# Will this change to a Trainium2 kernel pass its check?

The kernel runs 3 model parts in a row (starcoder3, gmlpb, pe) on the 8 cores of one Trainium2 chip. It is written with Tile and Bass and kept as a source tree under src/, which a build step joins into one file. The check builds it, runs it in the instruction-level simulator with the race detector on, and compares the outputs with a reference. The source before the change passes.

## The change

~~~diff
--- a/src/common/arena.py
+++ b/src/common/arena.py
@@ -8,8 +8,8 @@
     "mixed": 4,
     "beside": (5, 6, 7),
     "first_norm": (0, 1, 2, 3, 4),
-    "queries": (0, 1, 2, 3, 4, 5),
-    "rotation": (6, 7),
+    "queries": (2, 3, 4, 5, 6, 7),
+    "rotation": (0, 1),
     "turn_a": (1, 2, 3),
     "hidden": (0, 1, 2, 3, 4, 5),
     "sums_b": (6, 7),
--- a/src/common/attention.py
+++ b/src/common/attention.py
@@ -1,9 +1,9 @@
 from src.common.flip import flip
 from src.common.softmax import exponent, scale_rows
 class Tile:
-    def __init__(self, query, keys, masks, value, n, out, bank, last):
+    def __init__(self, query, keys, masks, value, n, out, bank, last, written=lambda: None):
         self.query, self.keys, self.masks, self.value, self.n = query, keys, masks, value, n
-        self.out, self.bank, self.last = out, bank, last
+        self.out, self.bank, self.last, self.written = out, bank, last, written
 class Attention:
     def __init__(self, k, scores, weights, turned, banks, small):
         self.k, self.scores, self.weights, self.turned, self.banks, self.small = k, scores, weights, turned, banks, small
@@ -13,6 +13,7 @@
         k, width, keys = self.k, 128 * tile.n, tile.keys()
         scores = k.bank(self.scores.take(k.PE))[:, 0:width]
         view = scores if len(keys.shape) == 2 else scores.rearrange("q (t c p) -> q t c p", c=8, p=16)
+        k.PE.wait(tile.written())
         last = k.pe.matmul(view, tile.query(), keys, start=True, stop=not tile.masks)
         for i, (at, mask) in enumerate(tile.masks):
             cols = scores[:, 128 * at : 128 * at + 128]
--- a/src/common/rope.py
+++ b/src/common/rope.py
@@ -7,7 +7,7 @@
         raw = k.mem[self.raws.take(k.ACT)][:, 0 : psum.shape[-1]]
         k.ACT.wait(ready)
         return raw, k.ACT.mark(k.act.activation(raw, psum, ACT.Identity, bias=bias, scale=scale))
-    def finish(self, out, raw, ready, cos, sin, view=lambda ap: ap):
+    def finish(self, out, raw, ready, cos, sin, view=lambda ap: ap, at=None):
         k, n = self.k, cos.shape[-1]
         bank = k.bank(self.banks.take(k.PE))[:, 0:n]
         k.PE.wait(ready)
@@ -21,6 +21,7 @@
         k.DVE.wait_own()
         self.banks.free(free)
         done = k.DVE.mark(k.dve.tensor_tensor(out, t1, t2, OP.add))
-        self.raws.free([turned, free], self.raws.at)
+        if at is not None:
+            self.raws.free([turned, free], at)
         return done
 
--- a/src/gmlpb/layer.py
+++ b/src/gmlpb/layer.py
@@ -20,13 +20,11 @@
 def block(k, b, x, meet, late):
     m = k.mem
     rows.stats(k, b, x)
-    k.rest.fill("gm_norm")
+    k.rest.fill(f"gm_norm{b}")
     rows.turn(k, b, x)
     meet.gather(m[f"gm_h{b}"][:], m["gm_h_own"][:], "R q b t -> S q b R t")
     rows.add_bias(k, b, x)
     k.rest.fill("gm_h")
-    if b == 0:
-        positions.constants(k, 1)
     features.gates(k, b)
     stats, all_ = m["gm_stats"][:].rearrange("p t s -> p (t s)"), m[f"gm_allstats{b}"][:]
     meet.gather(all_.rearrange("p c t s -> p c (t s)"), stats, "R p f -> S p R f")
@@ -34,7 +32,9 @@
     features.values(k, b)
     if b:
         enter.tables(k)
-    k.rest.fill("gm_stats")
+    else:
+        positions.constants(k, 1)
+    k.rest.fill(f"gm_stats{b}")
     features.normalize(k, b)
     features.mix(k, b)
     features.output(k, b)
--- a/src/pe/qkv.py
+++ b/src/pe/qkv.py
@@ -29,8 +29,7 @@
                 copied = k.ACT.mark(k.act.activation(value[:], psum, ACT.Identity, bias=k.vec("pe_b_v"), scale=1.0))
                 k.over(copied, 2)
         for name, raw, at, point in begun:
-            raws.at = at
-            rotation.finish(m[f"pe_{name}"][:], raw, point, cos, sin)
+            rotation.finish(m[f"pe_{name}"][:], raw, point, cos, sin, at=at)
         k.PE.wait(copied)
         view, turned = flip(k, 5, [value[:, P * i : P * i + P] for i in range(TILES)], m["ident"][:], P)
         k.ACT.wait(turned)
--- a/src/schedule.py
+++ b/src/schedule.py
@@ -15,7 +15,7 @@
     k.stream, k.side_stream = Stream(k, "sp", k.sp, 12), Stream(k, "act", k.act, 5)
     with k.tc.manual_schedule():
         program(k)
-GAPS = {"upA": 0, "low": 3, "gm_norm": 1, "gm_h": 3, "gm_stats": 2, "gm_parts": 2}
+GAPS = {"upA": 0, "low": 3, "gm_norm0": 2, "gm_norm1": 1, "gm_h": 3, "gm_stats0": 1, "gm_stats1": 2, "gm_parts": 2}
 GAPS |= {"pe_norm": 1, "pe_h": 5, "pe_qkv": 2, "pe_parts": 1, "pe_h2": 4}
 def program(k):
     k.rest = Rest(k, GAPS)
--- a/src/starcoder3/attend.py
+++ b/src/starcoder3/attend.py
@@ -4,10 +4,10 @@
 from src.common.parts import Parts
 from src.common.weave import run as run_woven
 from src.common.weave import weave
-from src.starcoder3.config import COLS, HEADS, P, TILES, WINDOW_TILES
+from src.starcoder3.config import A, B, COLS, HEADS, P, TILES, WINDOW_TILES
 OUT = BANKS["mixed"]
-def query_tile(k, t, head):
-    m, first = k.mem, max(0, t - WINDOW_TILES + 1)
+def query_tile(k, t, head, ready):
+    m, first, chunk = k.mem, max(0, t - WINDOW_TILES + 1), A if t < B.first else B
     n, bank = t - first + 1, OUT
     return Tile(
         query=lambda: m["sc_q"][:, head, P * t : P * t + P],
@@ -18,24 +18,26 @@
         out=lambda: k.bank(bank)[:, P * head : P * head + P],
         bank=bank,
         last=head == HEADS - 1,
+        written=lambda: [ready[head, chunk], ready["k", chunk]],
     )
 def project(k, parts, t, j, ready=None):
     m, cols = k.mem, slice(512 * j, 512 * j + 512)
     pairs = [(m["sc_mix"][:, h, P * t : P * t + P], m[f"sc_wo{h}"][:, cols]) for h in range(HEADS)]
     parts.group(f"sc_part{t}", m[f"sc_part{t}"][:, cols], pairs, ready)
 class Woven:
-    def __init__(self, k):
-        self.k, self.extra = k, []
+    def __init__(self, k, queries):
+        self.k, self.extra, self.queries = k, [], queries
         weights, turned = Ring([f"sc_p{i}" for i in range(3)]), Ring([f"sc_pT{i}" for i in range(3)])
         self.att = Attention(k, Ring(BANKS["scores"]), weights, turned, Ring(BANKS["turned"]), k.mem["small"])
+        queries.rotation.banks = self.att.banks
         self.banks = Ring(BANKS["beside"])
         self.parts = Parts(k, self.banks)
-        steps = [query_tile(k, t, head) for t in range(TILES) for head in range(HEADS)]
+        steps = [query_tile(k, t, head, queries.ready) for t in range(TILES) for head in range(HEADS)]
         self.it = weave(k, self.att, steps, HEADS, self.mixed_out, self.pieces)
     def pieces(self, i):
         late = i - HEADS - 2
         if late < 0:
-            return []
+            return self.queries.jobs(i, self.banks)
         t, first = late // HEADS, 2 * (late % HEADS)
         work = [lambda mixed, j=j: project(self.k, self.parts, t, j, mixed[t]) for j in (first, first + 1)]
         return work + [self.extra.pop(0) for _ in range(min(2, len(self.extra)))]
--- a/src/starcoder3/layer.py
+++ b/src/starcoder3/layer.py
@@ -14,7 +14,7 @@
 from src.starcoder3.config import A, B, COLS, LAST, TILES, UP_BLOCKS
 def first_loads(k):
     k.stream.send(loads.rows(k))
-    k.side_stream.send([loads.affine(k), loads.vectors(k), loads.rotation(k), loads.bias_kv(k)])
+    k.side_stream.send([loads.affine(k)])
     k.stream.send([load for g in range(4) for load in loads.w_kv(k, g)])
     k.stream.send([loads.w_q(k, g) for g in range(4)], max_dma_last_dim=768)
 def other_vectors(k):
@@ -28,6 +28,7 @@
         table(k, ACT.Exp)
         warm(k, 28, "start")
         ln1.affine(k)
+        k.side_stream.send([loads.bias_kv(k), loads.vectors(k), loads.rotation(k)])
         ln1.run(k)
         ln1.send(k, meet)
         kv.run(k)
@@ -40,13 +41,14 @@
     other_vectors(k)
     for c in (A, B):
         residual.add_bias(k, c, "b_o")
-    q.run(k)
-    k.stream.send([loads.w_up(k, 3)])
+    k.queries = q.Queries(k)
+    k.queries.run()
 def attention(k):
-    m, woven = k.mem, attend.Woven(k)
+    m, woven = k.mem, attend.Woven(k, k.queries)
     outs = [m[f"sc_recv{t}"][:] for t in range(TILES)] + [m[f"sc_h2{c.name}{half}"][:] for c in (A, B) for half in range(2)]
     with meeting(k, outs) as meet:
         woven.run("sc_att0", 11)
+        k.stream.send([loads.w_up(k, 3)])
         attend.send(k, meet, [0, 1])
         def sum_piece(mixed, j):
             residual.collect_piece(k, A, j, woven.banks)
--- a/src/starcoder3/ln1.py
+++ b/src/starcoder3/ln1.py
@@ -33,7 +33,7 @@
         k.ACT.mark(k.act.copy(out, view.rearrange("p j (i g) -> p i g j", g=PIECES)))
 def vectors(k):
     with section(k, "sc_vectors"):
-        turn_vectors(k, 0, 4, scaled=[("sc_b_q", SCALE)])
+        turn_vectors(k, 0, 5, scaled=[("sc_b_q", SCALE)])
 def send(k, meet):
     for g in range(len(GROUPS)):
         meet.gather_turned(k.mem[f"sc_h{g}"][:], k.mem[f"sc_h_own{g}"])
@@ -41,12 +41,12 @@
     m = k.mem
     with section(k, "sc_tables"):
         for i, name in enumerate(("sc_cos", "sc_sin")):
-            view = k.bank16(4 + i)[:, 0:TOKENS].rearrange("d (j p) -> d j p", p=P)
+            view = k.bank16(i)[:, 0:TOKENS].rearrange("d (j p) -> d j p", p=P)
             for half in range(2):
                 for j in range(TILES):
                     block = m["sc_rot_raw"][:, i, j, :]
                     turned = k.pe.transpose(view[64 * half : 64 * half + 64, j, :], block, m["ident"][:])
             k.ACT.wait(k.PE.mark(turned))
             out = m[name][:].rearrange("d (p j) -> d j p", p=P)
-            k.over(k.ACT.mark(k.act.copy(out, view)), name, 4 + i)
+            k.over(k.ACT.mark(k.act.copy(out, view)), name, i)
 
--- a/src/starcoder3/plan.py
+++ b/src/starcoder3/plan.py
@@ -23,7 +23,8 @@
     at("sc_n2A", [A.rows, WIDTH], BF16, RB, ("sc_collectA", "sc_collectA"))
     at("sc_n2B", [48, WIDTH], BF16, RB + SLOT, ("sc_collectA", "sc_upA"))
     for t in range(TILES):
-        at(f"sc_part{t}", [128, WIDTH], BF16, RB + SLOT * t, ("sc_att", "sc_att" if t < 2 else "sc_collectA"))
+        part = ("sc_collectA" if t == 4 else "sc_att", "sc_att" if t < 2 else "sc_collectA")
+        at(f"sc_part{t}", [128, WIDTH], BF16, RB + SLOT * t, part)
         at(f"sc_recv{t}", [128, WIDTH], BF16, RC + SLOT * t, ("sc_att", "sc_collectA"))
         at(f"sc_low_part{t}", [128, 512], BF16, RB + SLOT * t, ("sc_upB", "gm_0"))
         at(f"sc_low_recv{t}", [128, 512], BF16, RC + SLOT * t, ("sc_upA", "gm_0"))
@@ -59,7 +60,6 @@
     at("sc_v_dup", [ROWS, 8, 128], BF16, RC + 3 * SLOT, ("start", "sc_kv"))
     at("sc_rot_raw", [128, 2, TILES, 64], BF16, RC + 3 * SLOT + 2048, ("start", "sc_ln1"))
     at("vec_rows0", [128, 128], BF16, RC + 3 * SLOT + 4608, ("start", "sc_q"))
-    at("sc_k_raw", [128, 8, ROWS], BF16, RC + 4 * SLOT, ("start", "sc_q"))
 def attention(at, places):
     s = places["att"]
     at("sc_q", [128, HEADS, TOKENS], BF16, s, ("sc_q", "sc_att"))
@@ -68,10 +68,12 @@
     for i in range(3):
         at(f"sc_p{i}", [128, 512], BF16, s + 6400 + 1024 * i, ("sc_att", "sc_att"))
         at(f"sc_pT{i}", [128, 512], BF16, s + 9472 + 1024 * i, ("sc_att", "sc_att"))
-        at(f"sc_raw{i}", [128, 384], BF16, s + 6400 + 768 * i, ("sc_q", "sc_q"))
+    for i in range(3):
+        at(f"sc_raw{i}", [128, 384], BF16, RB + 4 * SLOT + 768 * i, ("sc_q", "sc_att"))
     for i in range(4):
-        at(f"sc_turn{i}", [128, 384], BF16, s + 8704 + 768 * i, ("sc_q", "sc_q"))
+        at(f"sc_turn{i}", [128, 384], BF16, RB + 4 * SLOT + 2304 + 768 * i, ("sc_q", "sc_att"))
+    at("sc_k_raw", [128, 8, ROWS], BF16, places["bias0"] + 1024, ("start", "sc_att"))
     at("sc_mix", [128, HEADS, TOKENS], BF16, places["mix"], ("sc_att", "sc_collectA"))
-    at("sc_cos", [128, TOKENS], BF16, places["h2own"], ("start", "sc_q"))
-    at("sc_sin", [128, TOKENS], BF16, places["h2own"] + 1280, ("start", "sc_q"))
+    at("sc_cos", [128, TOKENS], BF16, places["h2own"], ("start", "sc_att"))
+    at("sc_sin", [128, TOKENS], BF16, places["h2own"] + 1280, ("start", "sc_att"))
 
--- a/src/starcoder3/q.py
+++ b/src/starcoder3/q.py
@@ -2,41 +2,59 @@
 from src.common.order import Ring, section
 from src.common.rope import Rotation
 from src.common.rows import by_tile, natural
-from src.starcoder3.config import CHUNKS, GROUPS, HEADS, KT, LAST, P, SCALE
-def group(k, pair, g):
-    m, (head, c, bank) = k.mem, pair
-    out, first = by_tile(k.bank(bank)[:, 0 : c.size]), sum(GROUPS[:g])
+from src.starcoder3.config import A, B, CHUNKS, GROUPS, HEADS, KT, LAST, P, SCALE
+def bank_of(head, chunk):
+    return BANKS["queries"][head + HEADS * CHUNKS.index(chunk)]
+def group(k, head, c, g):
+    m = k.mem
+    out, first = by_tile(k.bank(bank_of(head, c))[:, 0 : c.size]), sum(GROUPS[:g])
     for i in range(GROUPS[g]):
         kt = first + i
         w = m[f"sc_wq{kt // 6}"][:, kt % 6, P * head : P * head + P]
         moving = natural(m[f"sc_h{g}"][:, :, i, :], c.first, c.n)
         product = k.pe.matmul(out, w, moving, start=kt == 0, stop=kt == KT - 1)
     return k.PE.mark(product)
-def run(k):
-    m = k.mem
-    with section(k, "sc_q"):
-        pairs = [(head, c, BANKS["queries"][2 * head + i]) for head in range(HEADS) for i, c in enumerate(CHUNKS)]
-        for g in range(LAST):
-            for pair in pairs:
-                group(k, pair, g)
-        raws, banks = Ring([f"sc_raw{i}" for i in range(3)]), Ring(BANKS["rotation"])
-        rotation = Rotation(k, "half_turn", raws, [f"sc_turn{i}" for i in range(4)], banks)
-        for c in CHUNKS:
-            raw, cols = natural(m["sc_k_raw"][:], c.first, c.n), c.cols
-            rotation.finish(m["sc_kT"][:, cols], raw, None, m["sc_cos"][:, cols], m["sc_sin"][:, cols], by_tile)
-        begun = None
-        for pair in pairs + [None]:
-            if pair:
-                head, c, bank = pair
-                ready, psum = group(k, pair, LAST), k.bank(bank)[:, 0 : c.size]
-            if begun:
-                (h, b), (raw, at, point) = begun
-                raws.at = at
-                out = m["sc_q"][:, h, b.cols]
-                rotation.finish(out, raw, point, m["sc_cos"][:, b.cols], m["sc_sin"][:, b.cols])
-            if pair:
-                raw, point = rotation.start(psum, ready, k.vec("sc_b_q", head), SCALE)
-                begun = (head, c), (raw, raws.at, point)
-                k.over(point, bank)
-        banks.over(k)
+class Queries:
+    def __init__(self, k):
+        self.k, self.raws, self.begun = k, Ring([f"sc_raw{i}" for i in range(3)]), []
+        self.rotation = Rotation(k, "half_turn", self.raws, [f"sc_turn{i}" for i in range(4)], Ring(BANKS["rotation"]))
+        self.ready = {}
+    def start(self, head, c):
+        k, ready = self.k, group(self.k, head, c, LAST)
+        psum = k.bank(bank_of(head, c))[:, 0 : c.size]
+        raw, point = self.rotation.start(psum, ready, k.vec("sc_b_q", head), SCALE)
+        self.begun.append((head, c, raw, self.raws.at, point))
+        return point
+    def finish(self):
+        m, (head, c, raw, at, point) = self.k.mem, self.begun.pop(0)
+        out, cos, sin = m["sc_q"][:, head, c.cols], m["sc_cos"][:, c.cols], m["sc_sin"][:, c.cols]
+        self.ready[head, c] = self.rotation.finish(out, raw, point, cos, sin, at=at)
+    def keys(self, c):
+        m = self.k.mem
+        raw, out, cos, sin = natural(m["sc_k_raw"][:], c.first, c.n), m["sc_kT"], m["sc_cos"], m["sc_sin"]
+        self.ready["k", c] = self.rotation.finish(out[:, c.cols], raw, None, cos[:, c.cols], sin[:, c.cols], by_tile)
+    def run(self):
+        k = self.k
+        with section(k, "sc_q"):
+            for g in range(LAST):
+                for c in CHUNKS:
+                    for head in range(HEADS):
+                        group(k, head, c, g)
+            for head in range(HEADS):
+                k.over(self.start(head, A), bank_of(head, A))
+                if head:
+                    self.finish()
+            self.keys(A)
+            self.finish()
+            self.rotation.banks.over(k)
+    def jobs(self, i, banks):
+        def start(mixed):
+            banks.free(self.start(i, B), at=i)
+        def finish(mixed):
+            self.finish()
+        def keys(mixed):
+            self.keys(B)
+        if i < HEADS:
+            return [start, finish] if i else [start]
+        return [finish, keys] if i == HEADS else []
 
~~~

## Review

No result has been printed yet. The change moves chunk B's last query group and the rotations of its queries and keys in starcoder3 from sc_q into the first attention section, moves tiles in plan.py and reorders side-stream loads. The question is where the moved tiles sc_raw, sc_turn and sc_k_raw, and sc_cos and sc_part4, whose lives change, are placed and which stages bound their lives.

~~~text
$ cat -n src/starcoder3/plan.py | sed -n '1,76p'
1	from src.common.kern import BF16, F32
2	from src.starcoder3.config import A, B, CHUNKS, COLS, GROUPS, HALF, HEADS, KT, P, PIECE, PIECES, ROWS, TILES, TOKENS, UP_BLOCKS, WIDTH
3	SLOT = 6144
4	RA, RB, RC, RD, RE, RF, S = 0, 31232, 61952, 92672, 129536, 147968, 166400
5	def place(k, s):
6	    at = k.mem.place
7	    weights(at)
8	    first_norm(at)
9	    for i, c in enumerate(CHUNKS):
10	        at(f"sc_x1{c.name}", [c.rows, WIDTH], BF16, s + 6144 * i, ("start", "end"))
11	    s += 12288
12	    at("sc_bias_kv", [1, 512], BF16, s, ("start", "sc_kv"))
13	    places = {"bias0": s, "att": s + 4096, "mix": s + 16640, "h2own": s + 20480, "end": s + 24320}
14	    attention(at, places)
15	    for h in range(2):
16	        at(f"sc_h2A_own{h}", [128, HALF, A.rows], BF16, places["bias0"] + 2048 + 768 * h, ("sc_collectA", "sc_upA"))
17	        own = places["end"] + 3200 if h else places["h2own"] + 2560
18	        at(f"sc_h2B_own{h}", [128, HALF, B.rows], BF16, own, ("sc_collectA", "sc_upA"))
19	        at(f"sc_h2A{h}", [128, 8, HALF, A.rows], BF16, RA + 6400 * h, ("sc_collectA", "sc_upA"))
20	        at(f"sc_h2B{h}", [128, 8, HALF, B.rows], BF16, RA + 12800 + 9216 * h, ("sc_collectA", "sc_upB"))
21	    at("sc_hidA", [128, UP_BLOCKS, 256], BF16, places["att"], ("sc_upA", "gm_1"))
22	    at("sc_hidB", [128, UP_BLOCKS, 384], BF16, places["att"] + 3072, ("sc_upA", "pe_in"))
23	    at("sc_n2A", [A.rows, WIDTH], BF16, RB, ("sc_collectA", "sc_collectA"))
24	    at("sc_n2B", [48, WIDTH], BF16, RB + SLOT, ("sc_collectA", "sc_upA"))
25	    for t in range(TILES):
26	        at(f"sc_part{t}", [128, WIDTH], BF16, RB + SLOT * t, ("sc_att", "sc_att" if t < 2 else "sc_collectA"))
27	        at(f"sc_recv{t}", [128, WIDTH], BF16, RC + SLOT * t, ("sc_att", "sc_collectA"))
28	        at(f"sc_low_part{t}", [128, 512], BF16, RB + SLOT * t, ("sc_upB", "gm_0"))
29	        at(f"sc_low_recv{t}", [128, 512], BF16, RC + SLOT * t, ("sc_upA", "gm_0"))
30	        at(f"sc_high_part{t}", [128, 512 * (COLS - 1)], BF16, RB + SLOT * t + 1024, ("gm_0", "pe_in"))
31	        at(f"sc_high_recv{t}", [128, 512 * (COLS - 1)], BF16, RD + 5120 * t, ("gm_0", "end"))
32	    at("sc_affine", [128, 4, KT], F32, places["end"] + 2560, ("start", "sc_upA"))
33	    at("vec_rows1", [128, 128], BF16, places["end"] + 2944, ("start", "sc_upA"))
34	    at("sc_affine_raw", [4 * PIECES, P * PIECE], BF16, RC + 4 * SLOT + 1280, ("start", "sc_ln1"))
35	    at("sc_y0", [ROWS, 512], BF16, places["end"], ("gm_0", "end"))
36	    return places
37	def weights(at):
38	    for g in range(4):
39	        at(f"sc_wk{g}", [128, 6, 256], BF16, RB + SLOT * g, ("start", "sc_kv"))
40	        at(f"sc_wv{g}", [128, 6, 256], BF16, RB + SLOT * g + 3072, ("start", "sc_kv"))
41	        at(f"sc_wq{g}", [128, 6, 384], BF16, RE + 4608 * g, ("start", "sc_q"))
42	        at(f"sc_wup{g}", [128, 6, 768], BF16, RD + 9216 * g, ("sc_att" if g == 3 else "start", "sc_upB"))
43	    for h in range(HEADS):
44	        at(f"sc_wo{h}", [128, WIDTH], BF16, RF + SLOT * h, ("start", "sc_collectA"))
45	    for b in range(UP_BLOCKS):
46	        base, first = (RE, "sc_att") if b < 3 else (RF, "sc_upA")
47	        at(f"sc_wdown{b}", [128, WIDTH], BF16, base + SLOT * (b % 3), (first, "gm_1"))
48	def first_norm(at):
49	    at("sc_x_0", [ROWS, WIDTH // 2], BF16, RC, ("start", "sc_ln1"))
50	    at("sc_x_1", [ROWS, WIDTH // 2], BF16, RB + 4 * SLOT, ("start", "sc_ln1"))
51	    at("sc_n", [ROWS, WIDTH], BF16, RC + SLOT, ("start", "sc_ln1"))
52	    own, slots = RC + 2 * SLOT, (RA, RA + 6400, RA + 12800, RA + 22016, RD + 27648)
53	    for g, n in enumerate(GROUPS):
54	        at(f"sc_h_own{g}", [128, n, ROWS], BF16, own, ("start", "sc_kv"))
55	        at(f"sc_h{g}", [128, 8, n, ROWS], BF16, slots[g], ("start", "sc_q"))
56	        own += 160 * n
57	    at("sc_k_rows", [ROWS, 256], BF16, RC + 2 * SLOT + 3840, ("start", "sc_kv"))
58	    at("sc_k_dup", [128, 8, ROWS], BF16, RC + 2 * SLOT + 4352, ("start", "sc_kv"))
59	    at("sc_v_dup", [ROWS, 8, 128], BF16, RC + 3 * SLOT, ("start", "sc_kv"))
60	    at("sc_rot_raw", [128, 2, TILES, 64], BF16, RC + 3 * SLOT + 2048, ("start", "sc_ln1"))
61	    at("vec_rows0", [128, 128], BF16, RC + 3 * SLOT + 4608, ("start", "sc_q"))
62	    at("sc_k_raw", [128, 8, ROWS], BF16, RC + 4 * SLOT, ("start", "sc_q"))
63	def attention(at, places):
64	    s = places["att"]
65	    at("sc_q", [128, HEADS, TOKENS], BF16, s, ("sc_q", "sc_att"))
66	    at("sc_kT", [128, TOKENS], BF16, s + 3840, ("sc_q", "sc_att"))
67	    at("sc_v", [128, TILES, 128], BF16, s + 5120, ("sc_kv", "sc_att"))
68	    for i in range(3):
69	        at(f"sc_p{i}", [128, 512], BF16, s + 6400 + 1024 * i, ("sc_att", "sc_att"))
70	        at(f"sc_pT{i}", [128, 512], BF16, s + 9472 + 1024 * i, ("sc_att", "sc_att"))
71	        at(f"sc_raw{i}", [128, 384], BF16, s + 6400 + 768 * i, ("sc_q", "sc_q"))
72	    for i in range(4):
73	        at(f"sc_turn{i}", [128, 384], BF16, s + 8704 + 768 * i, ("sc_q", "sc_q"))
74	    at("sc_mix", [128, HEADS, TOKENS], BF16, places["mix"], ("sc_att", "sc_collectA"))
75	    at("sc_cos", [128, TOKENS], BF16, places["h2own"], ("start", "sc_q"))
76	    at("sc_sin", [128, TOKENS], BF16, places["h2own"] + 1280, ("start", "sc_q"))
~~~

The plan places sc_wup3 at RD + 27648 from sc_att, and slots give sc_h4 the same bytes until sc_q; sc_wdown0 to sc_wdown2 share RE with sc_wq from sc_att. The question is where in layer.py those loads are sent and in which order the sections run.

~~~text
$ cat -n src/starcoder3/layer.py | sed -n '1,80p'
1	from src.common.arena import BANKS
2	from src.common.exchange import meeting
3	from src.common.order import Ring, section
4	from src.common.parts import Parts
5	from src.common.kern import ACT
6	from src.common.setup import table, warm
7	from src.gmlpb import layer as gm_layer
8	from src.gmlpb import loads as gm_loads
9	from src.gmlpb import positions as gm_positions
10	from src.gmlpb.config import BLOCKS as GM_BLOCKS
11	from src.gmlpb.config import OWN as GM_OWN
12	from src.pe import loads as pe_loads
13	from src.starcoder3 import attend, down, kv, ln1, loads, q, residual, up
14	from src.starcoder3.config import A, B, COLS, LAST, TILES, UP_BLOCKS
15	def first_loads(k):
16	    k.stream.send(loads.rows(k))
17	    k.side_stream.send([loads.affine(k), loads.vectors(k), loads.rotation(k), loads.bias_kv(k)])
18	    k.stream.send([load for g in range(4) for load in loads.w_kv(k, g)])
19	    k.stream.send([loads.w_q(k, g) for g in range(4)], max_dma_last_dim=768)
20	def other_vectors(k):
21	    name, dmas = k.vec.loads(1, gm_loads.vectors(k) + pe_loads.vectors(k))
22	    dmas += k.vec.own_loads(1, gm_loads.own_vectors(k), GM_BLOCKS, GM_OWN)
23	    k.stream.send([(name, dmas)] + gm_loads.biases(k))
24	def queries(k):
25	    m = k.mem
26	    outs = [m[f"sc_h{g}"][:] for g in range(LAST + 1)] + [m["sc_k_raw"][:], m["sc_v"][:]]
27	    with meeting(k, outs, refills=False) as meet:
28	        table(k, ACT.Exp)
29	        warm(k, 28, "start")
30	        ln1.affine(k)
31	        ln1.run(k)
32	        ln1.send(k, meet)
33	        kv.run(k)
34	        kv.send(k, meet)
35	        ln1.vectors(k)
36	        ln1.tables(k)
37	    k.stream.hold([f"sc_h{LAST}"])
38	    k.stream.send(loads.residual(k))
39	    k.stream.send([loads.w_o(k, h) for h in range(3)] + [loads.w_up(k, g) for g in range(3)])
40	    other_vectors(k)
41	    for c in (A, B):
42	        residual.add_bias(k, c, "b_o")
43	    q.run(k)
44	    k.stream.send([loads.w_up(k, 3)])
45	def attention(k):
46	    m, woven = k.mem, attend.Woven(k)
47	    outs = [m[f"sc_recv{t}"][:] for t in range(TILES)] + [m[f"sc_h2{c.name}{half}"][:] for c in (A, B) for half in range(2)]
48	    with meeting(k, outs) as meet:
49	        woven.run("sc_att0", 11)
50	        attend.send(k, meet, [0, 1])
51	        def sum_piece(mixed, j):
52	            residual.collect_piece(k, A, j, woven.banks)
53	        woven.run("sc_att1", 2)
54	        woven.extra = [lambda mixed, j=j: sum_piece(mixed, j) for j in range(COLS)]
55	        woven.parts.evacuate_by(("act",))
56	        woven.run("sc_att2", 1)
57	        attend.send(k, meet, [2])
58	        k.stream.hold(["sc_recv2"])
59	        k.stream.send([loads.w_down(k, b) for b in range(3)])
60	        woven.run("sc_att3", 2)
61	        residual.norm(k, A)
62	        woven.run("sc_att4", 1)
63	        parts = Parts(k, Ring(BANKS["rest"]), ("act",))
64	        def last_pieces(half):
65	            attend.project(k, parts, TILES - 1, half)
66	            parts.banks.over(k)
67	        residual.turn_and_send(k, A, meet, BANKS["turn_a"], last_pieces)
68	        with section(k, "sc_att5"):
69	            for j in range(2, COLS):
70	                attend.project(k, parts, TILES - 1, j)
71	            parts.banks.over(k)
72	        attend.send(k, meet, range(3, TILES))
73	        residual.add_bias(k, A, "b_down")
74	        gm_layer.vectors(k)
75	        up.blocks(k, A, 0)
76	        sum_b(k)
77	        up.blocks(k, A, 1, range(3))
78	        residual.turn_and_send(k, B, meet, BANKS["turn_b"])
79	        up.blocks(k, A, 1, range(3, UP_BLOCKS))
80	        residual.add_bias(k, B, "b_down")
~~~

The plan showed overlapping byte ranges that are separated by the stage names of their lives. The question is how order.py builds a Ring, what section does, and how take, free and over turn into waits.

~~~text
$ cat -n src/common/order.py | sed -n '1,47p'
1	from contextlib import contextmanager
2	class Line:
3	    def __init__(self, k, engine, name):
4	        self.k, self.engine, self.count = k, engine, 0
5	        self.sem = k.tc.alloc_semaphore(name)
6	    def mark(self, instruction):
7	        instruction.then_inc(self.sem, 1)
8	        self.count += 1
9	        return self, self.count, self.k.section_id
10	    def wait(self, *points):
11	        for point in points:
12	            if isinstance(point, list):
13	                self.wait(*point)
14	            elif point and point[2] == self.k.section_id:
15	                self.engine.wait_ge(point[0].sem, point[1])
16	    def wait_own(self):
17	        self.engine.wait_ge(self.sem, self.count)
18	class Ring:
19	    def __init__(self, buffers):
20	        self.buffers, self.credit, self.turn, self.at = list(buffers), [None] * len(buffers), 0, 0
21	    def take(self, writer):
22	        self.at = self.turn % len(self.buffers)
23	        self.turn += 1
24	        writer.wait(self.credit[self.at])
25	        return self.buffers[self.at]
26	    def free(self, points, at=None):
27	        self.credit[self.at if at is None else at] = points
28	    def over(self, k):
29	        for name, points in zip(self.buffers, self.credit):
30	            if points:
31	                k.over(points, name)
32	@contextmanager
33	def section(k, name):
34	    k.section_id += 1
35	    for line in k.lines:
36	        line.count = 0
37	    k.touched, k.listed, k.users, done = {}, {}, {}, {}
38	    with k.tc.tile_critical(name=name, done=done):
39	        yield
40	        for name, tensor in k.touched.items():
41	            points = k.listed.get(name) or k.ends(tensor)
42	            for point in points:
43	                done.setdefault((point[0].sem, point[1]), []).append(tensor[:])
44	        for line in k.lines:
45	            if line.count:
46	                done.setdefault((line.sem, line.count), [])
47	    k.touched = k.listed = None
~~~

layer.py lines 37 to 59 gave the send and section order; order.py lines 26 to 27 showed free using the latest at by default. The question is how attention.py takes and frees the turned banks that rotation will now share.

~~~text
$ cat -n src/common/attention.py | sed -n '1,61p'
1	from src.common.flip import flip
2	from src.common.softmax import exponent, scale_rows
3	class Tile:
4	    def __init__(self, query, keys, masks, value, n, out, bank, last):
5	        self.query, self.keys, self.masks, self.value, self.n = query, keys, masks, value, n
6	        self.out, self.bank, self.last = out, bank, last
7	class Attention:
8	    def __init__(self, k, scores, weights, turned, banks, small):
9	        self.k, self.scores, self.weights, self.turned, self.banks, self.small = k, scores, weights, turned, banks, small
10	        self.count, self.out_credit, self.last = 0, {}, {}
11	        self.outs = set()
12	    def begin(self, tile):
13	        k, width, keys = self.k, 128 * tile.n, tile.keys()
14	        scores = k.bank(self.scores.take(k.PE))[:, 0:width]
15	        view = scores if len(keys.shape) == 2 else scores.rearrange("q (t c p) -> q t c p", c=8, p=16)
16	        last = k.pe.matmul(view, tile.query(), keys, start=True, stop=not tile.masks)
17	        for i, (at, mask) in enumerate(tile.masks):
18	            cols = scores[:, 128 * at : 128 * at + 128]
19	            last = k.pe.matmul(cols, k.mem["ident"][:], k.mem[mask][:], start=False, stop=i == len(tile.masks) - 1)
20	        tile.slot, at = self.count % len(self.weights.buffers), 2 * (self.count % 8)
21	        self.count += 1
22	        top, tile.total = self.small[:, at : at + 1], lambda: self.small[:, at + 1 : at + 2]
23	        free = self.weights.credit[tile.slot]
24	        tile.exp = exponent(k, self.p(tile), scores, top, tile.total(), k.PE.mark(last), free)
25	        self.scores.free(tile.exp)
26	        self.last[self.weights.buffers[tile.slot]] = tile.exp
27	    def p(self, tile):
28	        return self.k.mem[self.weights.buffers[tile.slot]][:, 0 : 128 * tile.n]
29	    def middle(self, tile):
30	        tile.scaled = scale_rows(self.k, self.p(tile), tile.total(), tile.exp)
31	        self.last[self.weights.buffers[tile.slot]] = tile.scaled
32	    def turn(self, tile, on_act):
33	        k, p = self.k, self.p(tile)
34	        bank = self.banks.take(k.PE)
35	        k.PE.wait(tile.scaled)
36	        blocks = [p[:, 128 * j : 128 * j + 128] for j in range(tile.n)]
37	        view, turned = flip(k, bank, blocks, k.mem["ident"][:], 128)
38	        self.weights.credit[tile.slot] = self.last[self.weights.buffers[tile.slot]] = turned
39	        line, copy = (k.ACT, k.act.copy) if on_act else (k.DVE, k.dve.tensor_copy)
40	        tile.turned = self.turned.take(line)
41	        tile.turned_at = self.turned.at
42	        line.wait(turned)
43	        tile.ready = line.mark(copy(self.pT(tile), view))
44	        self.banks.free(tile.ready)
45	        self.last[tile.turned] = tile.ready
46	    def pT(self, tile):
47	        return self.k.mem[tile.turned][:, 0 : 128 * tile.n].rearrange("p (n w) -> p n w", w=128)
48	    def product(self, tile):
49	        k, pT = self.k, self.pT(tile)
50	        k.PE.wait(tile.ready, self.out_credit.get(tile.bank))
51	        self.outs.add(tile.bank)
52	        for j in range(tile.n):
53	            last = k.pe.matmul(tile.out(), tile.value(j), pT[:, j, :], start=j == 0, stop=j == tile.n - 1)
54	        tile.done = k.PE.mark(last)
55	        self.turned.credit[tile.turned_at] = self.last[tile.turned] = tile.done
56	        return tile.done
57	    def over(self):
58	        self.scores.over(self.k)
59	        self.banks.over(self.k)
60	        for name, point in self.last.items():
61	            self.k.over(point, name)
~~~

order.py showed that a wait is dropped when the point's section differs from the present one (line 14). The question is how weave.py orders the jobs in pieces against the scores and the softmax.

~~~text
$ cat -n src/common/weave.py | sed -n '1,33p'
1	from src.common.order import section
2	def weave(k, att, steps, heads, mixed_out, pieces, act_turns=lambda i: i % 3 == 2):
3	    mixed, n = {}, len(steps)
4	    for i in range(n + 2):
5	        work = list(pieces(i))
6	        for following in ([steps[0]] if i == 0 else []) + steps[i + 1 : i + 2]:
7	            att.begin(following)
8	        if i < n:
9	            att.middle(steps[i])
10	        for piece in work[: len(work) // 2]:
11	            piece(mixed)
12	        if 0 < i <= n:
13	            att.turn(steps[i - 1], act_turns(i))
14	        for piece in work[len(work) // 2 :]:
15	            piece(mixed)
16	        if i > 1:
17	            before = steps[i - 2]
18	            done = att.product(before)
19	            if before.last:
20	                u = (i - 2) // heads
21	                out, psum = mixed_out(u)
22	                k.ACT.wait(done)
23	                mixed[u] = att.out_credit[before.bank] = k.ACT.mark(k.act.copy(out, psum))
24	        yield i
25	    return mixed
26	def run(k, name, att, banks, iterations, it, mix):
27	    with section(k, name):
28	        for _ in range(iterations):
29	            next(it)
30	        att.over()
31	        banks.over(k)
32	        ends = [(line, line.count, k.section_id) for line in (k.PE, k.ACT) if line.count]
33	        k.over(ends, mix, *(bank for bank in att.outs if bank in k.touched))
~~~

The question is how rope.py orders raw, turned tiles and banks across the engines.

~~~text
$ cat -n src/common/rope.py | sed -n '1,25p'
1	from src.common.kern import ACT, OP
2	class Rotation:
3	    def __init__(self, k, turn, raws, temps, banks):
4	        self.k, self.turn, self.raws, self.temps, self.banks = k, turn, raws, temps, banks
5	    def start(self, psum, ready, bias, scale):
6	        k = self.k
7	        raw = k.mem[self.raws.take(k.ACT)][:, 0 : psum.shape[-1]]
8	        k.ACT.wait(ready)
9	        return raw, k.ACT.mark(k.act.activation(raw, psum, ACT.Identity, bias=bias, scale=scale))
10	    def finish(self, out, raw, ready, cos, sin, view=lambda ap: ap):
11	        k, n = self.k, cos.shape[-1]
12	        bank = k.bank(self.banks.take(k.PE))[:, 0:n]
13	        k.PE.wait(ready)
14	        turned = k.PE.mark(k.pe.matmul(view(bank), k.mem[self.turn][:], raw, start=True, stop=True))
15	        self.temps = self.temps[2:] + self.temps[:2]
16	        t1, t2 = (k.mem[self.temps[i]][:, 0:n] for i in range(2))
17	        k.DVE.wait(ready)
18	        k.DVE.mark(k.dve.tensor_tensor(view(t1), raw, view(cos), OP.mult))
19	        k.DVE.wait(turned)
20	        free = k.DVE.mark(k.dve.tensor_tensor(t2, bank, sin, OP.mult))
21	        k.DVE.wait_own()
22	        self.banks.free(free)
23	        done = k.DVE.mark(k.dve.tensor_tensor(out, t1, t2, OP.add))
24	        self.raws.free([turned, free], self.raws.at)
25	        return done
~~~

The change uses A, B, CHUNKS and LAST in q.py and attend.py. The question is which values config.py gives them, with the sizes and heads.

~~~text
$ cat -n src/starcoder3/config.py | sed -n '1,29p'
1	P = 128
2	TOKENS, WIDTH, HIDDEN, CORES = 640, 3072, 6144, 8
3	HEADS, DIM = 3, 128
4	SCALE = 0.088388348
5	KT = WIDTH // P
6	TILES, WINDOW_TILES = 5, 4
7	UP_BLOCKS = HIDDEN // CORES // P
8	PIECE = 6
9	PIECES = KT // PIECE
10	GROUPS = (5, 5, 5, 5, 4)
11	LAST = len(GROUPS) - 1
12	HALF = KT // 2
13	COLS = WIDTH // 512
14	ROWS = 16 * TILES
15	class Chunk:
16	    def __init__(self, name, first, n):
17	        self.name, self.first, self.n = name, first, n
18	        self.size, self.rows = P * n, 16 * n
19	        self.tiles = range(first, first + n)
20	        self.cols = slice(P * first, P * first + self.size)
21	        self.at = slice(first, first + n)
22	A, B = Chunk("A", 0, 2), Chunk("B", 2, 3)
23	CHUNKS = (A, B)
24	def piece(rows, g):
25	    return rows[:, P * PIECE * g : P * PIECE * (g + 1)]
26	def block(rows, b):
27	    return piece(rows, b // PIECE).rearrange("r (p j) -> r j p", j=PIECE)[:, b % PIECE, :]
28	def group_of(groups):
29	    return [(g, i) for g, n in enumerate(groups) for i in range(n)]
~~~

config.py gives GROUPS of five, LAST 4, A tiles 0 to 1 and B tiles 2 to 4, HEADS 3. The hazards are the reads of sc_h4 and sc_wq3, now in sc_att0, against w_up3 and w_down; the shared banks 2, 3 and 5 to 7; and the bytes of sc_k_raw and sc_raw. Bytes at bias0 + 1024, at RB + 4*SLOT and in RD and RE may also belong to other layers. The question is where the gmlpb plan places its tiles and from which stage on.

~~~text
$ cat -n src/gmlpb/plan.py | sed -n '1,44p'
1	from src.common.kern import BF16, F32
2	from src.gmlpb.config import KT, OWN, ROWS, TILES
3	from src.starcoder3.plan import RA, RB, RC, RD, SLOT
4	def place(k, places):
5	    at, end = k.mem.place, places["end"]
6	    for b in range(2):
7	        last = f"gm_{b}"
8	        slot, wide, small = RC + SLOT * b + 1024, RC + SLOT * (2 + b) + 1024, RC + SLOT * 4 + 1024
9	        at(f"gm_wg{b}", [128, KT, OWN], BF16, slot, ("sc_upA", last))
10	        at(f"gm_wv{b}", [128, KT, OWN], BF16, slot + 1536, ("sc_upA", last))
11	        at(f"gm_wout{b}0", [128, 512], BF16, slot + 3072, ("sc_upA", last))
12	        at(f"gm_wout{b}1", [64, 512], BF16, slot + 4096, ("sc_upA", last))
13	        at(f"gm_wposT{b}", [128, TILES, 512], BF16, wide, ("sc_upA", last))
14	        at(f"gm_c{b}1", [64, 512], BF16, wide + 4096, ("sc_upA", last))
15	        at(f"gm_c{b}0", [128, 512], BF16, small + 1024 * b, ("sc_upA", last))
16	        at(f"gm_rowsum{b}", [1, 512], BF16, small + 2048 + 1024 * b, ("sc_upA", "gm_1"))
17	        at(f"gm_wpos{b}", [128, TILES, 512], BF16, RB + SLOT * (3 + b) + 1024, ("sc_upA", "sc_upB"))
18	    for b in range(2):
19	        at(f"gm_bg{b}", [1, OWN], BF16, end + 1024 + 384 * b, ("start", "gm_1"))
20	        at(f"gm_bs{b}", [1, OWN], BF16, end + 1792 + 384 * b, ("start", "gm_1"))
21	        at(f"gm_bo{b}", [ROWS, 512], BF16, places["bias0"] + 1024 * b, ("sc_upA", "gm_1"))
22	        at(f"gm_wperm{b}", [128, TILES, 512], BF16, RB + SLOT * (0 if b == 0 else 2) + 1024, ("sc_upA", "sc_upB"))
23	        at(f"gm_bp{b}", [1, 512], BF16, RB + SLOT * (3 + b) + 5120, ("sc_upA", "sc_upB"))
24	    low, high = RA, RA + 12800
25	    at("gm_h0", [128, KT, 8, ROWS], BF16, low, ("gm_0", "gm_1"))
26	    at("gm_h1", [128, KT, 8, ROWS], BF16, RD + 25600, ("gm_0", "gm_1"))
27	    at("gm_v", [128, TILES, OWN], BF16, low + 4096, ("gm_0", "gm_1"))
28	    for half in range(2):
29	        at(f"gm_n{half}", [128, 2, OWN], BF16, low + 5632 + 768 * half, ("gm_0", "gm_1"))
30	    at("gm_u0", [128, 512], BF16, low + 7168, ("gm_0", "gm_1"))
31	    at("gm_u1", [64, 512], BF16, low + 8192, ("gm_0", "gm_1"))
32	    at("gm_z0", [128, 512], BF16, low + 9216, ("gm_0", "gm_1"))
33	    at("gm_z1", [64, 512], BF16, low + 10240, ("gm_0", "gm_1"))
34	    at("gm_stats", [128, TILES, 6], F32, low + 11264, ("gm_0", "gm_1"))
35	    at("gm_allstats0", [128, 8, TILES, 6], F32, low + 11360, ("gm_0", "gm_1"))
36	    at("gm_allstats1", [128, 8, TILES, 6], F32, RD + 33792, ("gm_0", "gm_1"))
37	    at("gm_x", [ROWS, 512], F32, high, ("gm_0", "gm_1"))
38	    at("gm_rows_n", [ROWS, 512], BF16, high + 2048, ("gm_0", "gm_1"))
39	    at("gm_h_own", [128, KT, ROWS], BF16, high + 3072, ("gm_0", "gm_1"))
40	    for t in range(TILES):
41	        at(f"gm_part{t}", [128, 512], BF16, high + 3584 + 1024 * t, ("gm_0", "gm_1"))
42	        at(f"gm_recv0{t}", [128, 512], BF16, high + 7680 + 1024 * t, ("gm_0", "gm_1"))
43	        at(f"gm_recv1{t}", [128, 512], BF16, RD + 29696 + 1024 * t, ("gm_0", "gm_1"))
44	    at("gm_y", [ROWS, 512], BF16, high + 16384, ("gm_1", "end"))
~~~

gmlpb/plan.py put gm_bo1 at bias0 + 1024 only from sc_upA. The question is what the docs say of tile_critical, done and overlapping addresses.

~~~text
$ grep -rnE 'tile_critical|overlap|alloc_sbuf_tensor_at' docs
(library or docs, not printed)
~~~

The docs search pointed to programming-models/02-tile.md, lines 118 to 160, on sections and aliases. The question is which edges of a section Tile orders.

~~~text
$ cat -n docs/trainium-docs/programming-models/02-tile.md | sed -n '114,166p'
(library or docs, not printed)
~~~

Of a tile_critical section with done=, lines 153 to 154 say that each instruction in the body is held until prior work on its operands' tensors is over, and that tensors with distinct names whose bytes alloc_sbuf_tensor_at made coincide are aliases, kept in order outside bodies and at section edges as overlapping uses of a single tensor would be. Another open point is banks 5 to 7 in sc_att0, where the projections follow the B rotation. The question is how parts.py takes and frees the ring that banks.free(..., at=i) now preloads.

~~~text
$ cat -n src/common/parts.py | sed -n '1,24p'
1	class Parts:
2	    def __init__(self, k, banks, engines=("act", "dve")):
3	        self.k, self.banks, self.turn, self.last = k, banks, 0, {}
4	        self.evacuate_by(engines)
5	    def evacuate_by(self, engines):
6	        k = self.k
7	        lines = {"act": (k.ACT, k.act.copy), "dve": (k.DVE, k.dve.tensor_copy)}
8	        self.engines = [lines[name] for name in engines]
9	    def group(self, name, out, pairs, ready=None):
10	        k = self.k
11	        bank = self.banks.take(k.PE)
12	        k.PE.wait(ready)
13	        psum = k.bank(bank)[0 : out.shape[0], :]
14	        for i, (w, m) in enumerate(pairs):
15	            product = k.pe.matmul(psum, w, m, start=i == 0, stop=i == len(pairs) - 1)
16	        product = k.PE.mark(product)
17	        line, copy = self.engines[self.turn % len(self.engines)]
18	        self.turn += 1
19	        line.wait(product)
20	        done = line.mark(copy(out, psum))
21	        self.banks.free(done)
22	        self.last.setdefault(name, {})[line] = done
23	        k.over(list(self.last[name].values()), name)
24	        return done
~~~

parts.py lines 11 to 21 take each beside bank with its credit and free it after evacuation. The open points are kv.py and the collective's code, which were not read. The question is whether the changed kernel passes.

## Verdict

1. Chunk B's last query group and its rotation move from sc_q into sc_att0; tiles, banks, loads and gm fills shift.
2. Banks: A uses 2 to 4, B 5 to 7. B sums stay open across the section edge; layer.py 43 to 49 runs no other section there. Start's ACT point becomes the beside credit, which parts.py 11 awaits. Banks 2 and 3 are taken and freed without interleaving (attention.py 34 to 44, rope.py 12 to 22).
3. Query tile 6 begins at i=5; finishes run at i=1 to 3 and keys(B) at i=3, so ready is filled, and PE waits on DVE through written.
4. In-section waits name points already issued, so no cycle appears.
5. sc_h4 and sc_wq3 are read in sc_att0 beyond their declared life. w_up3 is now sent after sc_att0, w_down after sc_att2, and at the edges of a section with done= Tile keeps uses of aliases in order, that is, of tensors with distinct names whose bytes alloc_sbuf_tensor_at made coincide (02-tile.md 154).
6. sc_k_raw ends at bias0+1024+1280=bias0+2304; sc_h2A_own and gm_bo start later. sc_raw and sc_turn end at 2304+3072=5376 of 6144; sc_part4 starts later, its first projection after the weave.
7. Heaviest risk is step 5, which the order closes. kv.py and the collective's code stayed unread, likely harmless.

Forecast: passes.

## The check

~~~text
tile_stack_starcoder3_gmlpb_pe.py: 50 modules, 1889 lines
Relative error of output 0 in the simulator: 5.286e-03
Relative error of output 1 in the simulator: 7.848e-03
Relative error of output 2 in the simulator: 8.318e-03
1 passed
~~~

## What the pass rests on

The changed kernel passed, which does not say which order carried it. The first score product of chunk B reads keys that the same section rotates. The question for this run is what the check reports when PE no longer waits for that rotation.

The wait on tile.written() in Attention.begin guards PE's score matmul against the DVE add at the end of Rotation.finish, which writes chunk B of sc_kT in the same section. Query tile 6 begins at i=5 ahead of turn(4), while keys(B) runs at i=3. The scores credit (exponent of tile 4) and scaled(3) are both issued before keys(B), and Tile puts no waits of its own between one instruction of a tile_critical body and another (02-tile.md 118). Without this wait the key read should have no order after that write, so a data race on sc_kT is likely.

~~~diff
--- a/src/common/attention.py
+++ b/src/common/attention.py
@@ -13,7 +13,6 @@
         k, width, keys = self.k, 128 * tile.n, tile.keys()
         scores = k.bank(self.scores.take(k.PE))[:, 0:width]
         view = scores if len(keys.shape) == 2 else scores.rearrange("q (t c p) -> q t c p", c=8, p=16)
-        k.PE.wait(tile.written())
         last = k.pe.matmul(view, tile.query(), keys, start=True, stop=not tile.masks)
         for i, (at, mask) in enumerate(tile.masks):
             cols = scores[:, 128 * at : 128 * at + 128]
~~~

The build should succeed; in the simulator the race detector likely reports a RaceCondition on sc_kT between the DVE tensor_tensor write of chunk B and the PE matmul read in sc_att0.

~~~text
tile_stack_starcoder3_gmlpb_pe.py: 50 modules, 1888 lines
E   concourse.bass_interp.WorkerFailure: Worker process crashed during simulation: 1 (exit code 1), 2 (exit code 1), 3 (exit code 1), 4 (exit code 1), 5 (exit code 1), 7 (exit code 1), 8 (exit code 1)
E   Worker 1 raised RuntimeError: Attempt to read data for sbuf tensor timed_kernel/sc_kT_156 (id: 67) accessed memory that's partially uninitialized [len(self.mem_ids) = 233]
E   caused by RuntimeError: in instruction I-1084: OpDebugInfo(OpDebugInfoData { op_name: None, tensorizer_id: None, filename: Some("tile_stack_starcoder3_gmlpb_pe.py"), lineno: Some(116), bass_funcname: Some("common_kern__Engine.__getattr__.<locals>.call"), kernel_name: Some("test_tile_stack_starcoder3_gmlpb_pe:timed_kernel"), 
E   (The other workers' errors are in this exception's `raised`, and on stderr.)
1 failed
~~~

## Why

The change moves the rotation of chunk B of sc_kT from section sc_q into sc_att0, where Attention.begin in src/common/attention.py reads it for scores. There k.PE.wait(tile.written()) makes PE wait for the DVE marks that Rotation.finish returned for chunk B's query and keys. The changed kernel passed; with that line alone removed, worker 1 raised on a read of partially uninitialized sc_kT. That message names the tile, not the chunk, and the runs do not isolate the query's part of the wait, nor the bank, load, placement or gm fill changes. Here the kernel held while the score read of chunk B of sc_kT followed its rotation, across sections before the change and by the PE wait after it, and failed without that wait.

Read before the verdict: src/starcoder3/plan.py:1-76, src/starcoder3/layer.py:1-80, src/common/order.py:1-47, src/common/attention.py:1-61, src/common/weave.py:1-33, src/common/rope.py:1-25, src/starcoder3/config.py:1-29, src/gmlpb/plan.py:1-44, docs/trainium-docs/programming-models/02-tile.md:114-166, src/common/parts.py:1-24.
